# Will this change to a Trainium2 kernel pass its check?

The kernel runs 3 model parts in a row (electra, cnx2, lstm) on the 8 cores of one Trainium2 chip. It is written with Tile and Bass and kept as a source tree under src/, which a build step joins into one file. The check builds it, runs it in the instruction-level simulator with the race detector on, and compares the outputs with a reference. The source before the change passes.

## The change

~~~diff
--- a/src/common/stream.py
+++ b/src/common/stream.py
@@ -1,10 +1,9 @@
-from src.common.order import follow
 RING = 24
 class Stream:
     def __init__(self, kit):
         self.kit, self.turn = kit, 0
         self.ring = [kit.tc.alloc_semaphore(f"stream{i}") for i in range(RING)]
-    def load(self, queue, tile, parts, after=None):
+    def load(self, queue, tile, parts):
         if queue == "pool":
             for dst, src in parts:
                 self.kit.nc.gpsimd.dma_start(out=dst, in_=src)
@@ -12,14 +11,12 @@
         tc, engine = self.kit.tc, {"sp": self.kit.nc.sync, "act": self.kit.nc.scalar}[queue]
         sem = self.ring[self.turn % RING]
         self.turn += 1
-        with tc.tile_critical(name=f"load{self.turn}", done={(sem, 16 * len(parts)): [tile]}) as section:
+        with tc.tile_critical(name=f"load{self.turn}", done={(sem, 16 * len(parts)): [tile]}):
             for dst, src in parts:
                 engine.dma_start(out=dst, in_=src).then_inc(sem, 16)
-        if after is not None:
-            follow(self.kit, section, after.ins, "a load that should not run beside an exchange")
     def hold(self, sign):
         self.kit.nc.sync.dma_start(out=self.kit.held[:], in_=sign)
-    def run(self, loads, after=None):
+    def run(self, loads):
         for queue, tile, parts in loads:
-            self.load(queue, tile, parts, after)
+            self.load(queue, tile, parts)
 
--- a/src/electra/out.py
+++ b/src/electra/out.py
@@ -2,4 +2,6 @@
 def send(kit, ex):
     y0 = kit.y0
     ex.gather((kit.y0_d[FIRST:, :], y0[HALO : HALO + MAIN, :], "R p d -> S (R p) d"), (kit.y0_d[0:FIRST, :], y0[WINDOW:OWN, :], "R p d -> S (R p) d"))
+def store(kit):
+    kit.store(kit.outs[0], kit.y0_d)
 
--- a/src/lstm/load.py
+++ b/src/lstm/load.py
@@ -30,11 +30,8 @@
 def feed_forward(kit):
     one = kit.ins["lstm_w_mup"].rearrange("(r c) n -> c r n", c=CELLS)
     two = one[P:CELLS, :, :].rearrange("p (j h) n -> h p j n", h=2)
-    up = [(kit.w_mup[:, 2 * i : 2 * i + 2, :], one[0:P, 2 * i : 2 * i + 2, :]) for i in range(4)]
-    up += [(kit.w_mup[i * GROUP : (i + 1) * GROUP, 8:K, :], two[i]) for i in range(2)]
-    src = kit.ins["lstm_w_mdown"].rearrange("(k p) n -> p k n", p=P)
-    down = [(kit.w_mdown[:, :, i * 384 : (i + 1) * 384], src[:, :, i * 384 : (i + 1) * 384]) for i in range(4)]
-    return [("sp", kit.w_mup, [part]) for part in up] + [("sp", kit.w_mdown, [part]) for part in down]
+    up = [(kit.w_mup[:, 0:8, :], one[0:P])] + [(kit.w_mup[i * GROUP : (i + 1) * GROUP, 8:K, :], two[i]) for i in range(2)]
+    return [("sp", kit.w_mup, up), ("sp", kit.w_mdown, [(kit.w_mdown[:], kit.ins["lstm_w_mdown"].rearrange("(k p) n -> p k n", p=P))])]
 def residual(kit, c):
     src, dst = kit.y1_d[c.start : c.start + c.rows, :].rearrange("p (r c) -> p r c", c=CELLS)[:, rows(kit.pid % 4, 1), :], c.tile(kit, "x_cols")
     if not c.narrow:
--- a/src/lstm/pipeline.py
+++ b/src/lstm/pipeline.py
@@ -1,34 +1,32 @@
 from src.common import warm
 from src.common.order import follow
-from src.lstm import gates, leave, load, mlp, norm, project, step
+from src.lstm import gates, leave, mlp, norm, project, step
 from src.lstm.chunks import CHUNKS
 from src.lstm.config import FILL, STEPS
 GAPS = {
-    0: [("fill", 1, 0), ("load", 0), ("load", 1)], 1: [("fill", 1, 1), ("load", 2), ("load", 3)], 2: [("fill", 2, 0), ("prepare", 0), ("load", 4), ("load", 5)],
-    3: [("fill", 2, 1), ("prepare", 1), ("load", 6), ("old", 0, 0)], 4: [("project", 0), ("load", 7), ("old", 0, 1)],
-    5: [("fill", 3, 0), ("norm", 0), ("load", 8), ("old", 0, 2)], 6: [("turn", 0), ("fill", 3, 1), ("load", 9), ("old", 0, 3)],
-    7: [("up", 0), ("old", 1, 0)], 8: [("project", 1), ("down", 0, 0), ("old", 1, 1)], 9: [("down", 0, 1), ("down", 0, 2), ("norm", 1), ("old", 1, 2)],
-    10: [("turn", 1), ("total", 0), ("prepare", 2), ("prepare", 3), ("old", 1, 3)], 11: [("project", 2)],
+    0: [("fill", 1, 0)], 1: [("fill", 1, 1)], 2: [("fill", 2, 0), ("prepare", 0), ("old", 0)], 3: [("fill", 2, 1), ("prepare", 1), ("old", 1)],
+    4: [("project", 0), ("old", 2)], 5: [("fill", 3, 0), ("norm", 0), ("old", 3)], 6: [("turn", 0), ("fill", 3, 1)], 7: [("up", 0)],
+    8: [("project", 1), ("down", 0, 0)], 9: [("down", 0, 1), ("down", 0, 2), ("norm", 1)], 10: [("turn", 1), ("prepare", 2), ("prepare", 3)],
+    11: [("project", 2), ("up", 1)],
 }
 TAIL = [
-    ("project", 3), ("up", 1), ("store", 0), ("norm", 2), ("down", 1, 0), ("turn", 2), ("norm", 3), ("down", 1, 1), ("down", 1, 2), ("turn", 3), ("up", 2),
-    ("total", 1), ("down", 2, 0), ("down", 2, 1), ("down", 2, 2), ("up", 3), ("down", 3), ("store", 1), ("total", 2), ("total", 3), ("store", 2), ("store", 3),
+    ("project", 3), ("norm", 2), ("down", 1, 0), ("turn", 2), ("norm", 3), ("down", 1, 1), ("down", 1, 2), ("total", 0), ("turn", 3), ("up", 2),
+    ("down", 2, 0), ("down", 2, 1), ("down", 2, 2), ("up", 3), ("down", 3), ("total", 1), ("store", 0), ("total", 2), ("total", 3),
+    ("store", 1), ("store", 2), ("store", 3),
 ]
 class Pipeline:
-    def __init__(self, kit, work, psum, ex, stream):
-        self.kit, self.work, self.psum, self.ex, self.stream = kit, work, psum, ex, stream
+    def __init__(self, kit, work, psum, ex):
+        self.kit, self.work, self.psum, self.ex = kit, work, psum, ex
         self.gates, self.began = {}, None
     def fill(self, q, g):
         if q not in self.gates:
             self.gates[q] = gates.open_fill(self.psum)
         gates.fill(self.kit, self.gates[q], q, g)
-    def old(self, i, quarter):
-        out, src = self.kit.outs[i], (self.kit.y0_d, self.kit.y1_d)[i]
+    def old(self, quarter):
+        out, src = self.kit.outs[1], self.kit.y1_d
         rows = out.shape[0] // 4
         part = slice(quarter * rows, (quarter + 1) * rows)
         follow(self.kit, self.kit.store(out[part, :], src[part, :]).ins, self.began.ins, "no state is on its way")
-    def load(self, i):
-        self.stream.run([load.feed_forward(self.kit)[i]], after=self.began)
     def prepare(self, q):
         project.prepare(self.kit, self.psum, CHUNKS[q])
     def project(self, q):
--- a/src/schedule.py
+++ b/src/schedule.py
@@ -49,8 +49,8 @@
     attention.run(kit, work, psum)
     psum.use(one=[0, 1, 2, 3, 4, 5, 6])
     mix.send(kit, ex)
-    stream.hold(kit.mix_in[0:1, 0, 0:16])
-    stream.run(electra_load.last(kit) + cnx2_load.first(kit) + own)
+    stream.hold(kit.mix_out[0:1, 0, 0:16])
+    stream.run(electra_load.last(kit) + cnx2_load.first(kit) + own + lstm_load.back(kit, 2, 3))
     for c in columns[1:]:
         c.turn(psum)
     taps.build(kit, 0, range(3))
@@ -59,7 +59,7 @@
     ffn.up(kit, psum)
     taps.build(kit, 0, range(3, 6))
     ffn.down(kit, work, psum)
-    stream.run(cnx2_load.rest(kit))
+    stream.run(cnx2_load.rest(kit) + lstm_load.drive(kit, 0))
 def second_layer(kit, ex, work, psum, stream):
     nc = kit.nc
     psum.use(one=[0, 1, 2], sum=[3, 6], two=[4], small=[6])
@@ -69,6 +69,11 @@
         conv.run(half)
     for b in range(BLOCKS):
         send(kit, work, psum, ex, b, conv)
+        stream.hold(kit.tile(f"h_out{b}")[0:1, 5, 0:16])
+        if b == 0:
+            stream.run(lstm_load.drive(kit, 1, 2, 3) + lstm_load.projection(kit))
+        else:
+            electra_out.store(kit)
         if b == 0:
             enter.residual(kit, 0, kit.taken0, 0, WINDOW, masked=True)
             taps.build(kit, 1, range(2))
@@ -81,9 +86,10 @@
                 tables.vectors(kit, psum, n)
         warm.spin(kit, psum, 6)
         up.run(kit, work, psum, b)
-        stream.hold(kit.tile(f"hid{b}")[0:1, 0, 0:16])
-        stream.run(lstm_load.drive(kit, 2, 3) + lstm_load.projection(kit) if b else lstm_load.back(kit, 2, 3))
         down.partial(kit, work, psum, ex, b, None if b else lambda: electra_out.send(kit, ex))
+        if b == 0:
+            stream.hold(kit.y_out0[0:1, 0, 5, HALO : HALO + 16])
+            stream.run(lstm_load.feed_forward(kit))
         if b == 0:
             taps.build(kit, 1, range(3, 5))
             taps.build(kit, 1, range(5, 6), nc.scalar)
@@ -98,13 +104,10 @@
                 conv.run(half)
             else:
                 cnx2_out.turned(kit, ex, half)
-        if b == 0:
-            stream.hold(kit.u1[0:1, 5, 0:16])
-            stream.run(lstm_load.drive(kit, 0, 1))
     cnx2_out.rows(kit, psum, ex)
 def third_layer(kit, ex, work, psum, stream):
     psum.use(gates_a=[0, 1], gates_b=[2, 3], one=[4, 5, 6])
     for c in CHUNKS:
         stream.run(lstm_load.residual(kit, c))
-    Pipeline(kit, work, psum, ex, stream).run()
+    Pipeline(kit, work, psum, ex).run()
 
~~~

## Review

The change moves weight loads between holds, drops the ordering of feed-forward loads, moves the y0 store, and reorders TAIL. Which files does the source tree hold?

~~~text
$ wc -l src/*
    1 src/NAME
  206 src/build.py
    9 src/cnx2/config.py
   23 src/cnx2/conv.py
   53 src/cnx2/down.py
   17 src/cnx2/enter.py
   25 src/cnx2/grn.py
   25 src/cnx2/load.py
   11 src/cnx2/out.py
   35 src/cnx2/plan.py
   11 src/cnx2/taps.py
   14 src/cnx2/up.py
   45 src/common/arena.py
   33 src/common/columns.py
   20 src/common/consts.py
   25 src/common/exchange.py
   30 src/common/kit.py
   16 src/common/norms.py
    4 src/common/order.py
   16 src/common/psum.py
   18 src/common/shards.py
   24 src/common/stream.py
    7 src/common/turns.py
    5 src/common/warm.py
   12 src/common/zone.py
   59 src/electra/attention.py
   11 src/electra/config.py
   21 src/electra/ffn.py
   38 src/electra/load.py
   14 src/electra/mix.py
    4 src/electra/out.py
   32 src/electra/plan.py
   26 src/electra/qkv.py
   17 src/lstm/chunks.py
   16 src/lstm/config.py
   31 src/lstm/gates.py
   19 src/lstm/leave.py
   43 src/lstm/load.py
   32 src/lstm/mlp.py
   30 src/lstm/norm.py
   58 src/lstm/pipeline.py
   45 src/lstm/plan.py
   28 src/lstm/project.py
   17 src/lstm/start.py
   25 src/lstm/step.py
   24 src/lstm/tables.py
    6 src/main.py
  109 src/schedule.py
 1390 total
~~~

The listing named the files, among them src/common/exchange.py. How does src/common/exchange.py order an exchange?

~~~text
$ cat -n src/common/exchange.py | sed -n '1,25p'
1	from contextlib import contextmanager
2	from src.common.kit import CORES
3	GROUP = [list(range(CORES))]
4	class Exchange:
5	    def __init__(self, kit, sems):
6	        self.kit, self.count, self.landings, self.cc = kit, sems, [], None
7	    def landing(self, *names):
8	        self.landings += [self.kit.sb[name] for name in names]
9	    def landing_in_dram(self, name, shape, dtype):
10	        self.kit.t[name] = self.kit.nc.dram_tensor(name, shape, dtype, addr_space="Shared")[:, :]
11	        self.landings.append(self.kit.t[name])
12	    @contextmanager
13	    def open(self):
14	        with self.kit.tc.collective(replica_groups=GROUP, shared_outs=[x[:] for x in self.landings], sems=self.count) as cc:
15	            self.cc, self.free = cc, list(cc.sems)
16	            yield
17	    def _send(self, parts, form):
18	        sem, total = self.free.pop(0), 0
19	        for out, src, pattern, *sizes in parts:
20	            total += self.cc.remote_dma_broadcast_einops(out, src, remote_sem=sem, sizes=sizes[0] if sizes else None, **{form: pattern})
21	        self.cc.wait_inc(sem, total, acquire=[part[0] for part in parts])
22	    def gather(self, *parts):
23	        self._send(parts, "repeat")
24	    def scatter(self, *parts):
25	        self._send(parts, "rearrange")
~~~

The pipeline of the third layer loses its load steps and its y0 store steps. How does src/lstm/pipeline.py walk GAPS and TAIL?

~~~text
$ cat -n src/lstm/pipeline.py | sed -n '1,58p'
1	from src.common import warm
2	from src.common.order import follow
3	from src.lstm import gates, leave, load, mlp, norm, project, step
4	from src.lstm.chunks import CHUNKS
5	from src.lstm.config import FILL, STEPS
6	GAPS = {
7	    0: [("fill", 1, 0), ("load", 0), ("load", 1)], 1: [("fill", 1, 1), ("load", 2), ("load", 3)], 2: [("fill", 2, 0), ("prepare", 0), ("load", 4), ("load", 5)],
8	    3: [("fill", 2, 1), ("prepare", 1), ("load", 6), ("old", 0, 0)], 4: [("project", 0), ("load", 7), ("old", 0, 1)],
9	    5: [("fill", 3, 0), ("norm", 0), ("load", 8), ("old", 0, 2)], 6: [("turn", 0), ("fill", 3, 1), ("load", 9), ("old", 0, 3)],
10	    7: [("up", 0), ("old", 1, 0)], 8: [("project", 1), ("down", 0, 0), ("old", 1, 1)], 9: [("down", 0, 1), ("down", 0, 2), ("norm", 1), ("old", 1, 2)],
11	    10: [("turn", 1), ("total", 0), ("prepare", 2), ("prepare", 3), ("old", 1, 3)], 11: [("project", 2)],
12	}
13	TAIL = [
14	    ("project", 3), ("up", 1), ("store", 0), ("norm", 2), ("down", 1, 0), ("turn", 2), ("norm", 3), ("down", 1, 1), ("down", 1, 2), ("turn", 3), ("up", 2),
15	    ("total", 1), ("down", 2, 0), ("down", 2, 1), ("down", 2, 2), ("up", 3), ("down", 3), ("store", 1), ("total", 2), ("total", 3), ("store", 2), ("store", 3),
16	]
17	class Pipeline:
18	    def __init__(self, kit, work, psum, ex, stream):
19	        self.kit, self.work, self.psum, self.ex, self.stream = kit, work, psum, ex, stream
20	        self.gates, self.began = {}, None
21	    def fill(self, q, g):
22	        if q not in self.gates:
23	            self.gates[q] = gates.open_fill(self.psum)
24	        gates.fill(self.kit, self.gates[q], q, g)
25	    def old(self, i, quarter):
26	        out, src = self.kit.outs[i], (self.kit.y0_d, self.kit.y1_d)[i]
27	        rows = out.shape[0] // 4
28	        part = slice(quarter * rows, (quarter + 1) * rows)
29	        follow(self.kit, self.kit.store(out[part, :], src[part, :]).ins, self.began.ins, "no state is on its way")
30	    def load(self, i):
31	        self.stream.run([load.feed_forward(self.kit)[i]], after=self.began)
32	    def prepare(self, q):
33	        project.prepare(self.kit, self.psum, CHUNKS[q])
34	    def project(self, q):
35	        project.run(self.kit, self.psum, self.ex, CHUNKS[q])
36	    def norm(self, q):
37	        norm.run(self.kit, self.work, self.psum, CHUNKS[q])
38	    def turn(self, q):
39	        norm.turned(self.kit, self.psum, self.ex, CHUNKS[q])
40	    def up(self, q):
41	        mlp.up(self.kit, self.psum, CHUNKS[q])
42	    def down(self, q, *third):
43	        (mlp.down if third else mlp.down_at_once)(self.kit, self.psum, self.ex, CHUNKS[q], *third)
44	    def total(self, q):
45	        leave.total(self.kit, self.psum, self.ex, CHUNKS[q])
46	    def store(self, q):
47	        leave.store(self.kit, CHUNKS[q])
48	    def run(self):
49	        warm.spin(self.kit, self.psum, 10)
50	        for g in range(2):
51	            self.fill(0, g)
52	        for i in range(STEPS):
53	            self.began = step.run(self.kit, self.work, self.ex, self.gates[i // FILL], i)
54	            self.emit(GAPS[i])
55	        self.emit(TAIL)
56	    def emit(self, items):
57	        for name, *args in items:
58	            getattr(self, name)(*args)
~~~

src/lstm/pipeline.py shows the old order total 0 before down 1 and total 1 before down 2; the change puts down 1 before total 0 and down 2 and 3 before total 1. The hazard lies in the shared landings part_in. Which chunks share a landing?

~~~text
$ cat -n src/lstm/chunks.py | sed -n '1,17p'
1	from src.lstm.config import BATCH
2	class Chunk:
3	    def __init__(self, q, first, steps):
4	        self.q, self.first, self.steps = q, first, steps
5	        self.rows = steps * BATCH
6	        self.piece = self.rows // 8
7	        self.start = first * BATCH
8	    def parts(self, kit):
9	        return kit.tile(f"part_in{LANDING[self.q]}")[0 : self.rows, :]
10	    @property
11	    def narrow(self):
12	        return self.rows == BATCH
13	    def tile(self, kit, name):
14	        return kit.tile(f"{name}{self.q}")
15	CHUNKS = [Chunk(q, first, steps) for q, (first, steps) in enumerate(((0, 4), (4, 4), (8, 3), (11, 1)))]
16	LANDING = (0, 1, 2, 0)
17	PIECES = sorted({c.piece for c in CHUNKS})
~~~

The landings in src/common/exchange.py feed readers. How does src/lstm/leave.py read the landing in total and store?

~~~text
$ cat -n src/lstm/leave.py | sed -n '1,19p'
1	from src.common.kit import ALU, F32, P
2	from src.lstm import tables
3	from src.lstm.chunks import CHUNKS
4	from src.lstm.config import CELLS, DIM
5	def landing(kit, c):
6	    if c is CHUNKS[-1]:
7	        return kit.y1T_in[0 : c.rows].rearrange("p r a t -> p (r a t)")[:, 0:DIM]
8	    return kit.part_in1[0 : c.rows, :] if c is CHUNKS[-2] else c.tile(kit, "y2_d")
9	def total(kit, psum, ex, c):
10	    nc, parts, y2 = kit.nc, c.parts(kit), c.tile(kit, "y2_")
11	    ps = psum.tile([P, 512], F32, name="y2_ps", tag="one")
12	    out = ps[0 : c.rows, 0:CELLS]
13	    nc.tensor.matmul(out, lhsT=kit.tile(f"pick{c.piece}")[:], rhs=kit.norm8[:, 2, :], start=True, stop=False)
14	    for r in range(8):
15	        nc.tensor.matmul(out, lhsT=tables.columns_of(kit, c.piece, r), rhs=parts[:, r * CELLS : (r + 1) * CELLS], start=False, stop=r == 7)
16	    nc.vector.tensor_tensor(y2[:], out, c.tile(kit, "o_in")[:], ALU.add)
17	    ex.gather((landing(kit, c), y2[:], "R (g i) c -> S (R i) (g c)", dict(i=c.piece)))
18	def store(kit, c):
19	    kit.store(kit.outs[2][c.start : c.start + c.rows, :], landing(kit, c))
~~~

The change moves ("up", 1) before ("project", 3) and ("total", 0) behind ("down", 1, 2). How do mlp.up, mlp.down and mlp.down_at_once in src/lstm/mlp.py use w_mup, w_mdown and the landings?

~~~text
$ cat -n src/lstm/mlp.py | sed -n '1,32p'
1	from src.common.kit import ACT, F32, P
2	from src.lstm.config import BATCH, DIM, K, KH, THIRDS
3	WIDTH = 512
4	def up(kit, psum, c):
5	    nc, h, hid = kit.nc, c.tile(kit, "hT_in"), c.tile(kit, "m_hid")
6	    for m in range(KH):
7	        ps = psum.tile([P, 512], F32, name="mup_ps", tag="one")
8	        out = ps[:, 0 : c.rows].rearrange("p (s i) -> p s i", i=c.piece)
9	        for k in range(K):
10	            nc.tensor.matmul(out, lhsT=kit.w_mup[:, k, m * P : (m + 1) * P], rhs=h[:, :, k, :], start=k == 0, stop=k == K - 1)
11	        nc.scalar.activation(hid[:, m, :], ps[:, 0 : c.rows], ACT.Relu, bias=kit.l_col("b_mup", m), scale=1.0)
12	def down(kit, psum, ex, c, n):
13	    nc, hid, part = kit.nc, c.tile(kit, "m_hid"), c.tile(kit, "part_out")
14	    ps = psum.tile([P, 512], F32, name="mdown_ps", tag="one")
15	    for k in range(KH):
16	        nc.tensor.matmul(ps[0 : c.rows, :], lhsT=hid[:, k, :], rhs=kit.w_mdown[:, k, n * WIDTH : (n + 1) * WIDTH], start=k == 0, stop=k == KH - 1)
17	    copy = nc.vector.tensor_copy if n % 2 else nc.scalar.copy
18	    copy(part[0 : c.rows, n * WIDTH : (n + 1) * WIDTH], ps[0 : c.rows, :])
19	    if n == THIRDS - 1:
20	        ex.scatter((c.parts(kit), part[0 : c.rows, :], "R (S i) c -> S (R i) c", dict(i=c.piece)))
21	def down_at_once(kit, psum, ex, c):
22	    nc, hid, part = kit.nc, c.tile(kit, "m_hid"), c.tile(kit, "part_out")
23	    rows, half = slice(0, THIRDS * BATCH), WIDTH // 2
24	    for i in range(2):
25	        ps = psum.tile([P, 512], F32, name="mdown_ps", tag="one")
26	        for k in range(KH):
27	            for n in range(THIRDS):
28	                lo = n * WIDTH + i * half
29	                nc.tensor.matmul(ps[n * BATCH : (n + 1) * BATCH, 0:half], lhsT=hid[:, k, :], rhs=kit.w_mdown[:, k, lo : lo + half], start=k == 0, stop=k == KH - 1)
30	        copy = nc.scalar.copy if i else nc.vector.tensor_copy
31	        copy(part[rows, i * half : (i + 1) * half], ps[rows, 0:half])
32	    ex.scatter((c.parts(kit), part[rows, 0:WIDTH], "R (n S i) c -> S (R i) (n c)", dict(n=THIRDS, i=c.piece)))
~~~

LANDING is (0, 1, 2, 0), and src/lstm/leave.py line 8 lands y2 of chunk 2 in part_in1, which total 1 reads; the change puts total 1 behind down 3 and ahead of total 2, with store 0 between them. Since part_in1 is read by total 1 and written by the gather of total 2, where does the Tile source describe the collective and wait_inc?

~~~text
$ grep -rnE 'def wait_inc|shared_outs|def collective|def remote_dma_broadcast_einops|acquire' lib/concourse/tile.py
(library or docs, not printed)
~~~

The search pointed to lib/concourse/tile.py line 727 for wait_inc. Does wait_inc itself place a wait on an engine?

~~~text
$ cat -n lib/concourse/tile.py | sed -n '727,806p'
(library or docs, not printed)
~~~

src/common/exchange.py line 21 waits on one of the block's own semaphores and sets no block_collective; by the docstring in lib/concourse/tile.py the marker of such a wait executes nothing itself. Chunk 3 lands in part_in0, which total 0 reads; the new TAIL has total 0 ahead of turn 3. Does norm.turned in src/lstm/norm.py run on the tensor engine before its gather, so that total 0 precedes a peer's down 3?

~~~text
$ cat -n src/lstm/norm.py | sed -n '1,30p'
1	from src.common.kit import ALU, BF, F32, P
2	from src.lstm.config import CELLS, EPS, GROUP
3	def run(kit, work, psum, c):
4	    nc, v, vectors, n = kit.nc, c.tile(kit, "o_in"), kit.tile(f"vectors{c.piece}"), c.rows
5	    tile = lambda name, m: work.tile([P, m], F32, name=name)[0:n, :]
6	    six, mv, both, var = tile("n_stats", 6), tile("n_mv", 2), tile("n_both", 2), tile("n_var", 1)
7	    nc.vector.bn_stats(six, v[:])
8	    nc.vector.bn_aggr(mv, six)
9	    nc.vector.scalar_tensor_tensor(mv[:, 1:2], mv[:, 0:1], mv[:, 0:1], mv[:, 1:2], ALU.mult, ALU.add)
10	    ps = psum.tile([P, 512], F32, name="n_ps", tag="one")
11	    nc.tensor.matmul(ps[0:n, 0:2], lhsT=kit.tile(f"mean{c.piece}")[:], rhs=mv, start=True, stop=True)
12	    nc.vector.tensor_copy(both, ps[0:n, 0:2])
13	    nc.vector.scalar_tensor_tensor(var, both[:, 0:1], both[:, 0:1], both[:, 1:2], ALU.mult, ALU.subtract)
14	    nc.vector.tensor_scalar(var, var, -1.0, EPS, ALU.mult, ALU.add)
15	    nc.gpsimd.tensor_tensor(var, var, kit.minus_half[0:n, :], ALU.pow)
16	    mid, h = tile("n_mid", CELLS), c.tile(kit, "normed")[:]
17	    nc.vector.scalar_tensor_tensor(mid, v[:], both[:, 0:1], vectors[:, 0, :], ALU.subtract, ALU.mult)
18	    nc.vector.scalar_tensor_tensor(h, mid, var, vectors[:, 1, :], ALU.mult, ALU.add)
19	def turned(kit, psum, ex, c):
20	    nc, n, h, out = kit.nc, c.rows, c.tile(kit, "normed"), c.tile(kit, "hT_out")
21	    ident = kit.ident[0:n, 0:n]
22	    ps = psum.tile([P, 1024], BF, name="turn_ps", tag="one")
23	    nc.tensor.transpose(ps[:, 0:n], h[:, 0:P], ident)
24	    for half in range(2):
25	        nc.tensor.transpose(ps[half * GROUP : (half + 1) * GROUP, P : P + n], h[:, P:CELLS], ident)
26	    nc.vector.tensor_copy(out[:, 0:8, :].rearrange("p r i -> p (r i)"), ps[:, 0:n])
27	    for half in range(2):
28	        part = slice(half * GROUP, (half + 1) * GROUP)
29	        nc.vector.tensor_copy(out[part, 8:12, :], ps[part, P : P + n].rearrange("p (j h i) -> p j h i", h=2, i=c.piece)[:, :, half, :])
30	    ex.gather((c.tile(kit, "hT_in")[:], out[:], "R p k i -> S p R k i"))
~~~

src/lstm/leave.py line 8 gives part_in1 as the landing for chunk 2, and Chunk.parts reads part_in by LANDING. Does any further line of the source touch part_in, or set block_collective or a barrier?

~~~text
$ grep -rnE 'part_in|\.parts\(|block_collective|barrier|follow\(|wait_inc|parts\b.*LANDING' src
src/schedule.py:27:        ex.landing(*[f"part_in{i}" for i in set(LANDING)], *[f"{name}{c.q}" for c in CHUNKS for name in ("o_in", "hT_in")])
src/common/stream.py:19:            follow(self.kit, section, after.ins, "a load that should not run beside an exchange")
src/common/order.py:2:def follow(kit, later, earlier, reason):
src/common/exchange.py:21:        self.cc.wait_inc(sem, total, acquire=[part[0] for part in parts])
src/lstm/mlp.py:20:        ex.scatter((c.parts(kit), part[0 : c.rows, :], "R (S i) c -> S (R i) c", dict(i=c.piece)))
src/lstm/mlp.py:32:    ex.scatter((c.parts(kit), part[rows, 0:WIDTH], "R (n S i) c -> S (R i) (n c)", dict(n=THIRDS, i=c.piece)))
src/lstm/plan.py:30:    out += [Buffer(f"part_in{i}", [P, DIM], BF, "start", "tail") for i in set(LANDING)]
src/lstm/leave.py:8:    return kit.part_in1[0 : c.rows, :] if c is CHUNKS[-2] else c.tile(kit, "y2_d")
src/lstm/leave.py:10:    nc, parts, y2 = kit.nc, c.parts(kit), c.tile(kit, "y2_")
src/lstm/chunks.py:9:        return kit.tile(f"part_in{LANDING[self.q]}")[0 : self.rows, :]
src/lstm/pipeline.py:29:        follow(self.kit, self.kit.store(out[part, :], src[part, :]).ins, self.began.ins, "no state is on its way")
~~~

src/lstm/norm.py lines 23 to 25 put turn on the tensor engine before its gather; the grep showed no block_collective in src/. The search pointed to lib/concourse/tile.py line 952: which earlier accesses does a broadcast wait for, those of its own core or also the peers' readers?

~~~text
$ cat -n lib/concourse/tile.py | sed -n '952,1031p'
(library or docs, not printed)
~~~

A race on part_in1 would depend on what a core must have received before total 2. Which exchanges and which landings does project.run in src/lstm/project.py use, so that orders between cores behind total 1 can be ruled in or out?

~~~text
$ cat -n src/lstm/project.py | sed -n '1,28p'
1	from src.common.kit import ALU, F32, P
2	from src.lstm.config import BATCH, CELLS, K, THIRDS, state_column
3	def tiles(c):
4	    if c.narrow:
5	        width = CELLS // THIRDS
6	        return [(c.first, slice(j * width, (j + 1) * width)) for j in range(THIRDS)]
7	    return [(c.first + st, slice(0, CELLS)) for st in range(c.steps)]
8	def band(i):
9	    return slice(i * BATCH, (i + 1) * BATCH)
10	def extent(c):
11	    return slice(0, len(tiles(c)) * BATCH), slice(0, CELLS // THIRDS if c.narrow else CELLS)
12	def prepare(kit, psum, c):
13	    parts, width = extent(c)
14	    ps = psum.tile([P, 512], F32, name="proj_ps", tag="one")
15	    for i, (_, cols) in enumerate(tiles(c)):
16	        kit.nc.tensor.matmul(ps[band(i), width], lhsT=kit.ones_row[:, 0:BATCH], rhs=kit.l_b_o[:, cols], start=True, stop=True)
17	    kit.nc.vector.tensor_tensor(c.tile(kit, "rest")[parts, width], ps[parts, width], c.tile(kit, "x_cols")[parts, width], ALU.add)
18	def run(kit, psum, ex, c):
19	    nc, (parts, width) = kit.nc, extent(c)
20	    out = c.tile(kit, "o_out")[parts, width]
21	    ps = psum.tile([P, 512], F32, name="proj_ps", tag="one")
22	    for k in range(K):
23	        at = state_column(k)
24	        for i, (step, cols) in enumerate(tiles(c)):
25	            nc.tensor.matmul(ps[band(i), width], lhsT=kit.trail[:, step, at : at + BATCH], rhs=kit.l_w_o[:, k, cols], start=k == 0, stop=k == K - 1)
26	    nc.vector.tensor_tensor(out, ps[parts, width], c.tile(kit, "rest")[parts, width], ALU.add)
27	    form, sizes = ("R (n S i) c -> S (R i) (n c)", dict(n=THIRDS, i=c.piece)) if c.narrow else ("R (S i) c -> S (R i) c", dict(i=c.piece))
28	    ex.scatter((c.tile(kit, "o_in")[:], out, form, sizes))
~~~

The project.run lines showed a scatter into o_in for every chunk, and the new TAIL has the last projection ahead of total 1, so it orders nothing behind that read. Does the check report a race on part_in1?

## Verdict

1. The change moves weight loads earlier, stores y0 earlier, and reorders TAIL: total 1 now follows down 3 and stands ahead of total 2, with store 0 between them.
2. part_in0: total 0 precedes turn 3 on the tensor engine (norm.py 23), and a peer's up 3 needs that gather (mlp.py 10) before down 3 writes part_in0. That closes part_in0.
3. part_in1: down 1 fills it (LANDING), total 1 reads it (leave.py 15), and total 2 of any core gathers y2 into it (leave.py 8, 17).
4. Before, total 1 preceded down 2, so part_in2 from each core followed that core's read. Now core B needs core A's down 2, which A sends before its total 1.
5. The wait in exchange.py 21 counts arrivals, and A's down 2 scatter stands ahead of its total 1; by the printed lines B's gather waits for no total 1 of A.
6. B may overwrite A's part_in1 while A reads it. This weighs most: a data race.

Forecast: data race.

## The check

~~~text
tile_stack_electra_cnx2_lstm.py: 46 modules, 1228 lines
E   concourse.bass_interp.WorkerRaceCondition: Worker process crashed during simulation: 1 (exit code 1), 2 (exit code 1), 3 (exit code 1), 5 (exit code 1), 6 (exit code 1), 7 (exit code 1), 8 (exit code 1)
E   Worker 1 raised bass_rust.RaceCondition: Multi-core race on part_in1_108: prior op issued by core 0, current op issued by core 1 (detected on core 0)
E   WRITE(part_in1_108) without proper synchronization with prior op READ(part_in1_108) which is core 0 PE instruction #3938, but this WRITE is only synchronized with core 0 PE instructions through #3826.
E   Prior Instruction I-3356 :  PE Matmult wait:S[DMAHOSTGEN1_88]>=208 out=[dt.float32@y2_ps_3354_set:[[512, 128], [1, 192]]] in=[dt.bfloat16@part_in1_108_set:[[1536, 128], [1, 192]], dt.bfloat16@spread16_1270_set+112:[[240, 128], [1, 128]]] start_tensor_calc=False stop_tensor_calc=False tile_size=(128, 128) tile_position=(0, 0) ldweights=False  layer=timed_kernel
E   Current Instruction I-3380 :  PL RemoteDMABroadcastHostgenTriggerAnt wait:S[DVE_88]>=335 out=[dt.bfloat16@part_in1_108_set:[[1536, 96], [1, 1536]]] in=[dt.bfloat16@y2_2_3368_set:[[192, 96], [1, 192]]] contiguous_bytes=384 remote_sem=142 remote_sem_name=collective_41_88 local_sem_update=SyncUpdate(sync_type='semaphore', id=191, ant_name='DMAHOSTGEN3_88', update_mode='sem-add-imm', update_value=16, update_reg=None) src_stride_d=0 src_stride_i=3145728 src_stride_j=262144 dst_stride_s=3145728 dst_stride_i=384 dst_stride_j=262144 dim_i=8 dim_j=12 dst_shared=False cce=0 cce_dtype=0 replica_group_size=8 port_peer_only=False  layer=timed_kernel
E   Prior READ AP: PhysicalAccessPattern(ap=[[1536, 128], [1, 192]], offset=0, dtype=dt.bfloat16, dynamic_ap_info=None, memref='part_in1_108', memsetref='part_in1_108_set', shape_register=None, bass_ap=None)
E   Current WRITE AP: PhysicalAccessPattern(ap=[[1536, 12], [192, 8], [1, 192]], offset=18432, dtype=dt.bfloat16, dynamic_ap_info=None, memref='part_in1_108', memsetref='part_in1_108_set', shape_register=None, bass_ap=None)
E   Shadow view of prior READ:2308
E   Shadow view of current WRITE:2344
E   Prior Instruction Traceback:
E     File "test_sim_stack_electra_cnx2_lstm.py", line 1161, in test_tile_stack_electra_cnx2_lstm
E       _rtest()
E     File "test_sim_stack_electra_cnx2_lstm.py", line 867, in test_tile_stack_electra_cnx2_lstm
E       _ret = tile_stack_electra_cnx2_lstm_kernel(tc, ins, outs)
E     File "src/main.py:6, in tile_stack_electra_cnx2_lstm_kernel
E       schedule__run(tc, ins, outs)
E     File "src/schedule.py:36, in schedule__run
E       schedule__third_layer(kit, ex, work, psum, stream)
E     File "src/schedule.py:112, in schedule__third_layer
E       lstm_pipeline__Pipeline(kit, work, psum, ex).run()
E     File "src/lstm/pipeline.py:53, in run
E       self.emit(lstm_pipeline__TAIL)
E     File "src/lstm/pipeline.py:56, in emit
E       getattr(self, name)(*args)
E     File "src/lstm/pipeline.py:43, in total
E       lstm_leave__total(self.kit, self.psum, self.ex, lstm_chunks__CHUNKS[q])
E     File "src/lstm/leave.py:15, in lstm_leave__total
E       nc.tensor.matmul(out, lhsT=lstm_tables__columns_of(kit, c.piece, r), rhs=parts[:, r * lstm_config__CELLS : (r + 1) * lstm_config__CELLS], start=False, stop=r == 7)
E   Current Instruction Traceback:
E     File "test_sim_stack_electra_cnx2_lstm.py", line 1161, in test_tile_stack_electra_cnx2_lstm
E       _rtest()
E     File "test_sim_stack_electra_cnx2_lstm.py", line 867, in test_tile_stack_electra_cnx2_lstm
E       _ret = tile_stack_electra_cnx2_lstm_kernel(tc, ins, outs)
E     File "src/main.py:6, in tile_stack_electra_cnx2_lstm_kernel
E       schedule__run(tc, ins, outs)
E     File "src/schedule.py:36, in schedule__run
E       schedule__third_layer(kit, ex, work, psum, stream)
E     File "src/schedule.py:112, in schedule__third_layer
E       lstm_pipeline__Pipeline(kit, work, psum, ex).run()
E     File "src/lstm/pipeline.py:53, in run
...
E       trigger = self.tc.nc.gpsimd.remote_dma_broadcast_einops(
E     File "concourse/bass.py", line 830, in remote_dma_broadcast_einops
E   (The other workers' errors are in this exception's `raised`, and on stderr.)
1 failed
~~~

## Finding the cause

The check reported the race on part_in1: core 1's broadcast of y2_2 writes what core 0's matmul of total 1 reads, ordered just through core 0 PE instruction 3826, while the read is 3938. Does total 1 ahead of down 2 restore the order between cores?

The race detector names part_in1: the read is the matmul in src/lstm/leave.py line 15, core 0 PE instruction 3938, and the write is core 1's gather of y2_2, whose landing for chunk 2 is part_in1 by leave.py line 8. Core 1's write is synchronized with core 0 PE instructions through 3826. Total 2 needs every core's down 2 scatter, so it follows whatever the tensor engine of a core did before its down 2. The old TAIL had total 1 ahead of down 2, and that made the scatter announce that part_in1 was read. The change moved ("total", 1) behind ("down", 3), so a peer can gather into part_in1 before the read.

~~~diff
--- a/src/lstm/pipeline.py
+++ b/src/lstm/pipeline.py
@@ -11,7 +11,7 @@
 }
 TAIL = [
     ("project", 3), ("norm", 2), ("down", 1, 0), ("turn", 2), ("norm", 3), ("down", 1, 1), ("down", 1, 2), ("total", 0), ("turn", 3), ("up", 2),
-    ("down", 2, 0), ("down", 2, 1), ("down", 2, 2), ("up", 3), ("down", 3), ("total", 1), ("store", 0), ("total", 2), ("total", 3),
+    ("total", 1), ("down", 2, 0), ("down", 2, 1), ("down", 2, 2), ("up", 3), ("down", 3), ("store", 0), ("total", 2), ("total", 3),
     ("store", 1), ("store", 2), ("store", 3),
 ]
 class Pipeline:
~~~

The kernel likely passes: each core reads part_in1 in total 1 on its tensor engine before the matmuls of down 2, and a peer's total 2 needs the scatter of that down 2. Part_in0 stays ordered through turn 3.

~~~text
tile_stack_electra_cnx2_lstm.py: 46 modules, 1228 lines
Relative error of output 0 in the simulator: 3.222e-03
Relative error of output 1 in the simulator: 4.461e-03
Relative error of output 2 in the simulator: 5.401e-03
1 passed
~~~

## Why

Total 1 reads part_in1 on the tensor engine (src/lstm/leave.py line 15); total 2's gather lands in that tile on every core (lines 8, 17). Total 2 reads part_in2, which every core's down 2 scatter fills (src/lstm/mlp.py line 20). Ahead of down 2, total 1's read preceded that core's scatter; behind down 3, where the change put it, it does not. The race detector found core 1's write synchronized with core 0 PE instructions only through #3826, short of the read, #3938. Moving only total 1 back ahead of down 2 passed; no place between down 2 and down 3 was run.

In these runs, total 2's gather into part_in1 raced with a peer's read where total 1 stood behind down 2 and down 3; where it stood ahead of down 2, the check passed.

Read before the verdict: src/common/exchange.py:1-25, src/lstm/pipeline.py:1-58, src/lstm/chunks.py:1-17, src/lstm/leave.py:1-19, src/lstm/mlp.py:1-32, lib/concourse/tile.py:727-806, src/lstm/norm.py:1-30, lib/concourse/tile.py:952-1031, src/lstm/project.py:1-28.
